# Will this change to a Trainium2 kernel pass its check?

The kernel runs 3 model parts in a row (tinyllama, hgrn, minicpm2) on the 8 cores of one Trainium2 chip. It is written with Tile and Bass and kept as a source tree under src/, which a build step joins into one file. The check builds it, runs it in the instruction-level simulator with the race detector on, and compares the outputs with a reference. The source before the change passes.

## The change

~~~diff
--- a/src/common/boxes.py
+++ b/src/common/boxes.py
@@ -30,6 +30,9 @@
         spare, busy = self.wide[0][(self.turn[0] + 1) % 2], self.wide[1][(self.turn[1] + 1) % 2]
         flat += [spare[0:HALF, 0:n], busy[0:HALF, n // 2 : n + n // 2]]
         return [x.rearrange("p (r f) -> p r f", r=CORES) for x in flat]
+    def spare(self, c):
+        n = CORES * 2 * WIDTH
+        return self.hid[:, c * n : (c + 1) * n].rearrange("p (r j t) -> p r j t", r=CORES, j=2)
     def hidden(self, first, tiles):
         lo, n = first * CORES * WIDTH, tiles * CORES * WIDTH
         return self.hid[:, lo : lo + n].rearrange("p (r i t) -> p r i t", r=CORES, i=tiles)
--- a/src/common/glu.py
+++ b/src/common/glu.py
@@ -15,31 +15,32 @@
             self.banks = [self.kit.bank("acc", [P, 2, t]) for _ in self.tiles]
             self.factors.sums()
         lo, hi = len(self.feed) * n // parts, len(self.feed) * (n + 1) // parts
-        for ps, (first, m) in zip(self.banks, self.tiles):
-            for at, (k, rows, x) in enumerate(self.feed[lo:hi], lo):
+        for ps, first in zip(self.banks, self.tiles):
+            for at, (k, x) in enumerate(self.feed[lo:hi], lo):
                 for half, w in enumerate(self.weights):
-                    nc.tensor.matmul(ps[0:m, half, :], w.at(k, first, m, rows), x, start=at == half == 0, stop=at == len(self.feed) - 1, skip_group_check=True)
+                    done = nc.tensor.matmul(ps[:, half, :], w.at(k, first, P), x, start=at == half == 0, stop=at == len(self.feed) - 1, skip_group_check=True)
         if n == 0:
             self.factors.spread()
+        return done
     def settle(self):
         for i, ps in enumerate(self.banks):
             self.leave(i, ps)
     def tile(self, i):
-        nc, (lo, m), t = self.kit.nc, self.tiles[i], self.hid.shape[-1]
+        nc, lo, t = self.kit.nc, self.tiles[i], self.hid.shape[-1]
         if i == 0:
             self.factors.sums()
         ps = self.kit.bank("acc", [P, 2, t])
         for half, w in enumerate(self.weights):
-            accumulate(nc, ps[0:m, half, :], [(w.at(k, lo, m, rows), x) for k, rows, x in self.feed])
+            accumulate(nc, ps[:, half, :], [(w.at(k, lo, P), x) for k, x in self.feed])
         if i == 0:
             self.factors.spread()
         self.leave(i, ps)
     def leave(self, i, ps):
-        nc, m, t = self.kit.nc, self.tiles[i][1], self.hid.shape[-1]
+        nc, t = self.kit.nc, self.hid.shape[-1]
         both, act = self.kit.glu_work(i)
-        nc.vector.tensor_mul(both[0:m], ps[0:m], self.factors.out[0:m].unsqueeze(1).to_broadcast([m, 2, t]))
-        nc.scalar.activation(act[0:m], both[0:m, 0, :], ACT.Silu)
-        nc.vector.tensor_mul(self.hid[0:m, i, :], act[0:m], both[0:m, 1, :])
+        nc.vector.tensor_mul(both[:], ps[:], self.factors.out[:].unsqueeze(1).to_broadcast([P, 2, t]))
+        nc.scalar.activation(act[:], both[:, 0, :], ACT.Silu)
+        nc.vector.tensor_mul(self.hid[:, i, :], act[:], both[:, 1, :])
         if self.box is not None and i % 2:
             self.kit.line.gather(self.box[:, :, i - 1 : i + 1, :], self.hid[:, i - 1 : i + 1, :])
 class Parts:
@@ -51,11 +52,11 @@
         ps = self.kit.bank("acc", [P, 2, self.hid.shape[-1]])
         for j in range(2):
             col = (2 * s + j) * P
-            self.last = accumulate(self.kit.nc, ps[:, j, :], [(self.w.at(i, col, P, m), self.hid[0:m, i, :]) for i, (_, m) in enumerate(self.tiles)])
+            self.last = accumulate(self.kit.nc, ps[:, j, :], [(self.w.at(i, col, P), self.hid[:, i, :]) for i in range(len(self.tiles))])
         self.evac.copy(self.part[:, s], ps[:])
 def close(kit, got, x1, out):
     nc = kit.nc
-    ps = kit.bank("acc", list(x1.shape))
+    ps = kit.bank("tr", list(x1.shape))
     for r in range(got.shape[1]):
         done = nc.tensor.matmul(ps[:].rearrange("p j t -> p (j t)"), kit.consts.ident[:], got[:, r].rearrange("p j t -> p (j t)"), start=r == 0, stop=r == got.shape[1] - 1)
     nc.vector.tensor_add(out, ps[:], x1)
@@ -73,11 +74,10 @@
             self.ps = self.kit.bank("acc", [P, 2, t])
         for r in range(self.box.shape[1]):
             for i in range(first, min(first + 2, last)):
-                m = self.tiles[i][1]
                 for j in range(2):
                     begin, end = first == r == i == j == 0, r == self.box.shape[1] - 1 and i == last - 1
-                    lhsT = self.w.at(r * last + i, j * P, P, m)
-                    done = nc.tensor.matmul(self.ps[:, j, :], lhsT, self.box[0:m, r, i, :], start=begin, stop=end, skip_group_check=True)
+                    lhsT = self.w.at(r * last + i, j * P, P)
+                    done = nc.tensor.matmul(self.ps[:, j, :], lhsT, self.box[:, r, i, :], start=begin, stop=end, skip_group_check=True)
                     self.arrived.setdefault(first // 2, done)
     def leave(self):
         self.kit.nc.vector.tensor_add(self.out, self.ps[:], self.x1)
--- a/src/common/weights.py
+++ b/src/common/weights.py
@@ -12,9 +12,9 @@
         self.ranges = part_sizes(k, parts)
         self.tiles = tiles or [kit.take(f"{name}.{i}") for i in range(parts)]
         self.place = {kk: (i, kk - a) for i, (a, b) in enumerate(self.ranges) for kk in range(a, b)}
-    def at(self, k, lo, n, p=P):
+    def at(self, k, lo, n):
         i, kk = self.place[k]
-        return self.tiles[i][0:p, kk, lo : lo + n]
+        return self.tiles[i][:, kk, lo : lo + n]
     def loads(self, *sources):
         out = []
         for tile, (a, b) in zip(self.tiles, self.ranges):
--- a/src/hgrn/config.py
+++ b/src/hgrn/config.py
@@ -6,7 +6,7 @@
 CH = 192
 CT = 96
 HID = 512
-HID_TILES = tuple((i * 128, 128) for i in range(4))
+HID_TILES = (0, 128, 256, 384)
 SHIFT = 1.5
 SHARDS = {
     "hgrn_w_y": (None, ALL),
--- a/src/hgrn/ffn.py
+++ b/src/hgrn/ffn.py
@@ -14,7 +14,7 @@
     gx_all, ss_all = kit.kept["h_feed"][c]
     rstd, hid = kit.take(f"h_rstd{c}"), kit.take(f"h_hid{c}")
     factors = norms.Factors(kit, ss_all[0:OWNERS, :], kit.take(f"h_rstd_col{c}"), rstd, D)
-    feed = [(k, P, gx_all[:, k // 2, k % 2, :]) for k in range(KT)]
+    feed = [(k, gx_all[:, k // 2, k % 2, :]) for k in range(KT)]
     return glu.GateUp(kit, feed, kit.kept["h_w_gu"], HID_TILES, factors, hid, box(kit, c))
 def box(kit, c):
     return kit.boxes.hidden(c * len(HID_TILES), len(HID_TILES))
--- a/src/schedule.py
+++ b/src/schedule.py
@@ -80,22 +80,25 @@
     push(h_project.loads(kit) + h_oproj.loads(kit), after=down.last)
 def second_layer(kit):
     push = kit.stream.push
-    up = t_ffn.gate_up(kit, 1).steps()
-    steps.run(up[:3])
+    up = t_ffn.gate_up(kit, 1)
+    wave = up.wave_steps(4)
+    steps.run(wave[:1])
     mark = t_ffn.close(kit, 0)
     h_enter.send(kit, 0)
-    steps.run(up[3:4])
+    push(h_ffn.loads(kit), after=mark)
+    steps.run(wave[1:2])
     h_enter.send_sums(kit, 0)
-    push(h_ffn.loads(kit), after=mark)
-    steps.run(up[4:])
+    steps.run(wave[2:])
+    push(m_cache.key_loads(kit) + m_qkv.loads(kit) + h_ffn.down_loads(kit))
+    ahead = h_project.steps(kit, 0)
+    steps.run(ahead[:4])
     down = t_ffn.down(kit, 1)
     steps.run(down.steps())
     t_ffn.deal(kit, 1)
-    push(m_cache.key_loads(kit) + m_qkv.loads(kit) + h_ffn.down_loads(kit))
-    steps.run(h_project.steps(kit, 0))
+    steps.run(ahead[4:])
+    h_oproj.send(kit, 0)
     t_ffn.close(kit, 1)
     h_enter.send(kit, 1)
-    h_oproj.send(kit, 0)
     h_oproj.run(kit, 0)
     h_enter.send_sums(kit, 1)
     m_cache.turn_keys(kit, Evac(kit.nc), range(0, 3))
@@ -117,14 +120,12 @@
     push = kit.stream.push
     push(m_oproj.loads(kit) + m_ffn.loads(kit), after=m_qkv.run(kit))
     m_attention.scores(kit)
-    for c in range(COUNT):
-        for i in range(2):
-            done.store(c, i, toks[0][c], kit.outs[0])
+    for layer, out in enumerate(kit.outs[:2]):
+        for c in range(COUNT):
+            for i in range(2):
+                done.store(c, i, toks[layer][c], out)
     m_attention.mix(kit)
     m_oproj.run(kit)
-    for c in range(COUNT):
-        for i in range(2):
-            done.store(c, i, toks[1][c], kit.outs[1])
     m_ffn.run(kit)
     m_close.run(kit)
 
--- a/src/tinyllama/config.py
+++ b/src/tinyllama/config.py
@@ -5,7 +5,8 @@
 E = 64
 HID = 704
 OWN = 256
-HID_TILES = ((0, 128), (128, 128), (256, 128), (384, 128), (512, 128), (640, 64))
+HID_TILES = (0, 128, 256, 384, 512, HID - 128)
+REPEATED = 64
 TILES = 3
 SCALE = 0.125
 GU_PARTS = 4
--- a/src/tinyllama/ffn.py
+++ b/src/tinyllama/ffn.py
@@ -3,27 +3,29 @@
 from src.common.stream import Load
 from src.common.types import CORES, P
 from src.common.weights import Weights, rows, zipped
-from src.tinyllama.config import D, GU_PARTS, HID_TILES, KT
+from src.tinyllama.config import D, GU_PARTS, HID, HID_TILES, KT, REPEATED
 def loads(kit):
     kit.kept["t_w_gu"] = pair = [Weights(kit, f"t_w_{name}", KT, GU_PARTS) for name in ("gate", "up")]
     return zipped(*[w.loads((0, rows(kit.ins[f"tinyllama_w_{name}"]))) for w, name in zip(pair, ("gate", "up"))])
 def down_loads(kit):
     kit.kept["t_w_down"] = w = Weights(kit, "t_w_down", len(HID_TILES), len(HID_TILES))
-    src = kit.ins["tinyllama_w_down"]
-    return [Load(tile, ((tile[0:m, 0, :], src[lo : lo + m, :]),)) for tile, (lo, m) in zip(w.tiles, HID_TILES)]
+    src, last = kit.ins["tinyllama_w_down"], w.tiles[-1]
+    kit.nc.gpsimd.memset(last[0:REPEATED], 0.0)
+    loads = [Load(tile, ((tile[:, 0, :], src[lo : lo + P, :]),)) for tile, lo in zip(w.tiles, HID_TILES[:-1])]
+    return loads + [Load(last, ((last[REPEATED:P, 0, :], src[HID - P + REPEATED : HID, :]),))]
 def gate_up(kit, c):
     gx_all, ss_all = kit.kept["t_feed"][c]
     rstd, hid = kit.take(f"t_rstd{c}"), kit.take(f"t_hid{c}")
     factors = norms.Factors(kit, ss_all, kit.take(f"t_rstd_col{c}"), rstd, D)
-    feed = [(2 * r + j, P, gx_all[:, r, j, :]) for r in range(CORES) for j in range(2)]
+    feed = [(2 * r + j, gx_all[:, r, j, :]) for r in range(CORES) for j in range(2)]
     kit.kept.setdefault("t_hid", []).append(hid)
     return glu.GateUp(kit, feed, kit.kept["t_w_gu"], HID_TILES, factors, hid)
 def down(kit, c):
-    part = kit.kept["t_part"] = kit.take(f"t_part{c}")
+    part = kit.kept["t_part"] = kit.boxes.spare(c)
     return glu.Parts(kit, kit.kept["t_hid"][c], kit.kept["t_w_down"], HID_TILES, part, Evac(kit.nc))
 def deal(kit, c):
     got = kit.boxes.next(c)
-    kit.line.scatter(got, kit.kept.pop("t_part")[:])
+    kit.line.scatter(got, kit.kept.pop("t_part"))
     kit.kept.setdefault("t_got", []).append(got)
 def close(kit, c):
     y = kit.take(f"t_y{c}")
--- a/src/tinyllama/plan.py
+++ b/src/tinyllama/plan.py
@@ -1,7 +1,7 @@
 from src.common import weights
 from src.common.arena import Buf, each
 from src.common.chunks import HALF, HALVES, TOKENS, WIDTH
-from src.common.types import BF16, CORES, F32, P
+from src.common.types import BF16, F32, P
 from src.tinyllama.config import D, E, GU_PARTS, HEADS, HID, HID_TILES, KT, OWN, TILES
 PLAN = [
     *[Buf(f"t_x{j}", (P, D), BF16, "start", "start") for j in range(TILES)],
@@ -37,7 +37,6 @@
     *weights.bufs("t_w_gate", KT, HID, GU_PARTS, "start", "t_ffn1"),
     *weights.bufs("t_w_up", KT, HID, GU_PARTS, "start", "t_ffn1"),
     *weights.bufs("t_w_down", len(HID_TILES), D, len(HID_TILES), "start", "h_project"),
-    *each("t_part", (P, CORES, 2, WIDTH), BF16, "t_ffn", "h_project"),
     *each("t_hid", (P, len(HID_TILES), WIDTH), BF16, "t_ffn", "h_project"),
     *each("t_y", (P, 2, WIDTH), BF16, "t_ffn", "m_close"),
 ]
~~~

## Review

The diff moves t_part into kit.boxes.spare(c), a view of boxes.hid in src/common/boxes.py. Question: how large is hid, which other views share its columns, and what do next and the turn counters hand out?

~~~text
$ cat -n src/common/boxes.py | sed -n '1,60p'
1	from src.common.arena import Buf
2	from src.common.chunks import COUNT, HALF, WIDTH
3	from src.common.types import BF16, CORES, F32, P
4	HID_TILES = 8
5	PLAN = [
6	    *[Buf(f"box{c}{i}", (P, CORES * 2 * WIDTH), BF16, "start", "end") for c in range(COUNT) for i in range(2)],
7	    *[Buf(f"row_box{c}{i}", (CORES, WIDTH), F32, "start", "end") for c in range(COUNT) for i in range(2)],
8	    Buf("hid_box", (P, CORES * HID_TILES * WIDTH), BF16, "start", "end"),
9	]
10	class Boxes:
11	    def __init__(self, arena):
12	        self.wide = [[arena.take(f"box{c}{i}") for i in range(2)] for c in range(COUNT)]
13	        self.rows = [[arena.take(f"row_box{c}{i}") for i in range(2)] for c in range(COUNT)]
14	        self.hid = arena.take("hid_box")
15	        self.turn, self.row_turn = [0] * COUNT, [0] * COUNT
16	    def all(self):
17	        pairs = [box for kind in (self.wide, self.rows) for pair in kind for box in pair]
18	        return [box[:] for box in (*pairs, self.hid)]
19	    def next(self, c, width=WIDTH, parts=2):
20	        box = self.wide[c][self.turn[c] % 2]
21	        self.turn[c] += 1
22	        return box[:, 0 : CORES * parts * width].rearrange("p (r j t) -> p r j t", r=CORES, j=parts)
23	    def next_row(self, c):
24	        box = self.rows[c][self.row_turn[c] % 2]
25	        self.row_turn[c] += 1
26	        return box[:]
27	    def outputs(self):
28	        n = CORES * 2 * P
29	        flat = [self.hid[0:HALF, i * n : (i + 1) * n] for i in range(CORES * HID_TILES * WIDTH // n)]
30	        spare, busy = self.wide[0][(self.turn[0] + 1) % 2], self.wide[1][(self.turn[1] + 1) % 2]
31	        flat += [spare[0:HALF, 0:n], busy[0:HALF, n // 2 : n + n // 2]]
32	        return [x.rearrange("p (r f) -> p r f", r=CORES) for x in flat]
33	    def hidden(self, first, tiles):
34	        lo, n = first * CORES * WIDTH, tiles * CORES * WIDTH
35	        return self.hid[:, lo : lo + n].rearrange("p (r i t) -> p r i t", r=CORES, i=tiles)
~~~

The hid_box is P by CORES * 8 * WIDTH, live start to end; hidden(0, 4) covers the first 32 * WIDTH columns per partition, and spare(0), spare(1) are columns 0 to 16 * WIDTH and 16 to 32 * WIDTH, inside it. Hazard A: a peer's hidden gather may land on spare(1) before its scatter has read it. Question, from the schedule hunks: in which order do the phases run?

~~~text
$ cat -n src/schedule.py | sed -n '30,109p'
30	from src.tinyllama import qkv as t_qkv
31	from src.tinyllama import vectors as t_vectors
32	def run(tc, ins, outs):
33	    plan = [*consts.PLAN, *workspace.PLAN, *boxes.PLAN, *outputs.PLAN, *t_plan.PLAN, *h_plan.PLAN, *m_plan.PLAN]
34	    with tc.sbuf_pool(name="arena", bufs=1) as sbuf, tc.psum_pool(name="banks", bufs=1) as psum:
35	        arena = Arena(sbuf, plan)
36	        mail = boxes.Boxes(arena)
37	        kit = Kit(tc, tc.nc, ins, outs, arena, Banks(psum), Stream(tc), mail, Line(tc, mail.all()))
38	        with tc.manual_schedule(engines={PE, POOL}):
39	            first_loads(kit)
40	            first_layer(kit)
41	            second_layer(kit)
42	            third_layer(kit)
43	def first_loads(kit):
44	    push = kit.stream.push
45	    push(t_embed.loads(kit))
46	    kit.start()
47	    t_embed.small_loads(kit)
48	    push(t_qkv.loads(kit))
49	    kit.find_core()
50	    push(t_oproj.loads(kit))
51	def first_layer(kit):
52	    push = kit.stream.push
53	    t_embed.run(kit)
54	    t_qkv.double_key(kit)
55	    t_qkv.run(kit)
56	    late = t_ffn.loads(kit)
57	    push(late[:6])
58	    t_vectors.add(kit)
59	    h_vectors.add(kit)
60	    m_setup.vectors(kit)
61	    t_attention.start(kit)
62	    t_attention.scores(kit, 0)
63	    t_attention.scores(kit, 1)
64	    t_attention.mix(kit, 0)
65	    t_attention.scores(kit, 2)
66	    t_attention.mix(kit, 1)
67	    t_oproj.send(kit, 0)
68	    t_attention.mix(kit, 2)
69	    t_oproj.send(kit, 1)
70	    kit.vectors.finish()
71	    h_project.biases(kit)
72	    m_setup.matrices(kit)
73	    for c in range(COUNT):
74	        mark = t_oproj.run(kit, c)
75	    push(late[6:] + t_ffn.down_loads(kit), after=mark)
76	    steps.run(t_ffn.gate_up(kit, 0).wave_steps(4))
77	    down = t_ffn.down(kit, 0)
78	    steps.run(down.steps())
79	    t_ffn.deal(kit, 0)
80	    push(h_project.loads(kit) + h_oproj.loads(kit), after=down.last)
81	def second_layer(kit):
82	    push = kit.stream.push
83	    up = t_ffn.gate_up(kit, 1).steps()
84	    steps.run(up[:3])
85	    mark = t_ffn.close(kit, 0)
86	    h_enter.send(kit, 0)
87	    steps.run(up[3:4])
88	    h_enter.send_sums(kit, 0)
89	    push(h_ffn.loads(kit), after=mark)
90	    steps.run(up[4:])
91	    down = t_ffn.down(kit, 1)
92	    steps.run(down.steps())
93	    t_ffn.deal(kit, 1)
94	    push(m_cache.key_loads(kit) + m_qkv.loads(kit) + h_ffn.down_loads(kit))
95	    steps.run(h_project.steps(kit, 0))
96	    t_ffn.close(kit, 1)
97	    h_enter.send(kit, 1)
98	    h_oproj.send(kit, 0)
99	    h_oproj.run(kit, 0)
100	    h_enter.send_sums(kit, 1)
101	    m_cache.turn_keys(kit, Evac(kit.nc), range(0, 3))
102	    steps.run(h_project.steps(kit, 1))
103	    h_oproj.send(kit, 1)
104	    push(m_cache.value_loads(kit), after=kit.kept["h_arrived"])
105	    steps.run(h_ffn.gate_up(kit, 0).steps())
106	    h_oproj.run(kit, 1)
107	    m_setup.blanks(kit)
108	    m_qkv.double(kit)
109	    m_cache.turn_keys(kit, Evac(kit.nc), range(3, 12))
~~~

In the glu.py hunks close changes its bank kind from acc to tr, and in the schedule hunk second_layer now uses wave_steps, as first_layer already does: how do wave_steps, wave and Down take banks, and which stay held between steps?

~~~text
$ cat -n src/common/glu.py | sed -n '1,80p'
1	from src.common import norms
2	from src.common.matmul import accumulate
3	from src.common.types import ACT, P
4	class GateUp:
5	    def __init__(self, kit, feed, weights, tiles, factors, hid, box=None):
6	        self.kit, self.feed, self.weights, self.tiles, self.factors, self.hid = kit, feed, weights, tiles, factors, hid
7	        self.box = box
8	    def steps(self):
9	        return [lambda i=i: self.tile(i) for i in range(len(self.tiles))]
10	    def wave_steps(self, parts):
11	        return [*[lambda n=n: self.wave(n, parts) for n in range(parts)], self.settle]
12	    def wave(self, n, parts):
13	        nc, t = self.kit.nc, self.hid.shape[-1]
14	        if n == 0:
15	            self.banks = [self.kit.bank("acc", [P, 2, t]) for _ in self.tiles]
16	            self.factors.sums()
17	        lo, hi = len(self.feed) * n // parts, len(self.feed) * (n + 1) // parts
18	        for ps, (first, m) in zip(self.banks, self.tiles):
19	            for at, (k, rows, x) in enumerate(self.feed[lo:hi], lo):
20	                for half, w in enumerate(self.weights):
21	                    nc.tensor.matmul(ps[0:m, half, :], w.at(k, first, m, rows), x, start=at == half == 0, stop=at == len(self.feed) - 1, skip_group_check=True)
22	        if n == 0:
23	            self.factors.spread()
24	    def settle(self):
25	        for i, ps in enumerate(self.banks):
26	            self.leave(i, ps)
27	    def tile(self, i):
28	        nc, (lo, m), t = self.kit.nc, self.tiles[i], self.hid.shape[-1]
29	        if i == 0:
30	            self.factors.sums()
31	        ps = self.kit.bank("acc", [P, 2, t])
32	        for half, w in enumerate(self.weights):
33	            accumulate(nc, ps[0:m, half, :], [(w.at(k, lo, m, rows), x) for k, rows, x in self.feed])
34	        if i == 0:
35	            self.factors.spread()
36	        self.leave(i, ps)
37	    def leave(self, i, ps):
38	        nc, m, t = self.kit.nc, self.tiles[i][1], self.hid.shape[-1]
39	        both, act = self.kit.glu_work(i)
40	        nc.vector.tensor_mul(both[0:m], ps[0:m], self.factors.out[0:m].unsqueeze(1).to_broadcast([m, 2, t]))
41	        nc.scalar.activation(act[0:m], both[0:m, 0, :], ACT.Silu)
42	        nc.vector.tensor_mul(self.hid[0:m, i, :], act[0:m], both[0:m, 1, :])
43	        if self.box is not None and i % 2:
44	            self.kit.line.gather(self.box[:, :, i - 1 : i + 1, :], self.hid[:, i - 1 : i + 1, :])
45	class Parts:
46	    def __init__(self, kit, hid, w_down, tiles, part, evac):
47	        self.kit, self.hid, self.w, self.tiles, self.part, self.evac = kit, hid, w_down, tiles, part, evac
48	    def steps(self):
49	        return [lambda s=s: self.owner(s) for s in range(self.part.shape[1])]
50	    def owner(self, s):
51	        ps = self.kit.bank("acc", [P, 2, self.hid.shape[-1]])
52	        for j in range(2):
53	            col = (2 * s + j) * P
54	            self.last = accumulate(self.kit.nc, ps[:, j, :], [(self.w.at(i, col, P, m), self.hid[0:m, i, :]) for i, (_, m) in enumerate(self.tiles)])
55	        self.evac.copy(self.part[:, s], ps[:])
56	def close(kit, got, x1, out):
57	    nc = kit.nc
58	    ps = kit.bank("acc", list(x1.shape))
59	    for r in range(got.shape[1]):
60	        done = nc.tensor.matmul(ps[:].rearrange("p j t -> p (j t)"), kit.consts.ident[:], got[:, r].rearrange("p j t -> p (j t)"), start=r == 0, stop=r == got.shape[1] - 1)
61	    nc.vector.tensor_add(out, ps[:], x1)
62	    return done
63	class Down:
64	    def __init__(self, kit, box, w_down, tiles, x1, out):
65	        self.kit, self.box, self.w, self.tiles, self.x1, self.out = kit, box, w_down, tiles, x1, out
66	        self.arrived = {}
67	    def steps(self):
68	        pairs = range(0, len(self.tiles), 2)
69	        return [*[lambda i=i: self.pair(i) for i in pairs], self.leave]
70	    def pair(self, first):
71	        nc, t, last = self.kit.nc, self.out.shape[-1], len(self.tiles)
72	        if first == 0:
73	            self.ps = self.kit.bank("acc", [P, 2, t])
74	        for r in range(self.box.shape[1]):
75	            for i in range(first, min(first + 2, last)):
76	                m = self.tiles[i][1]
77	                for j in range(2):
78	                    begin, end = first == r == i == j == 0, r == self.box.shape[1] - 1 and i == last - 1
79	                    lhsT = self.w.at(r * last + i, j * P, P, m)
80	                    done = nc.tensor.matmul(self.ps[:, j, :], lhsT, self.box[0:m, r, i, :], start=begin, stop=end, skip_group_check=True)
~~~

The glu lines show that wave 0 takes one acc bank per tile, so six, and holds them until settle, while close today takes acc. Hazard B: with close on tr between waves, bank slots may be short or may wrap. Question, following kit.bank: how many slots do acc and tr have, and do they share memory?

~~~text
$ cat -n src/common/banks.py | sed -n '1,40p'
1	from concourse import mybir
2	BANK_BYTES = 2048
3	RINGS = {"acc": (0, 1, 2, 3, 4, 5), "wide": (0, 2, 4), "tr": (6, 7)}
4	class Banks:
5	    def __init__(self, pool):
6	        self.pool, self.turn, self.count = pool, dict.fromkeys(RINGS, 0), 0
7	    def take(self, ring, shape, dtype=mybir.dt.float32):
8	        bank = RINGS[ring][self.turn[ring] % len(RINGS[ring])]
9	        self.turn[ring] += 1
10	        self.count += 1
11	        return self.pool.tile(list(shape), dtype, name=f"{ring}{self.count}", offset=bank * BANK_BYTES)
~~~

The glu lines also showed every w.at call there passing a fourth argument, rows or m, for a parameter that the diff removes. Hazards C and D: a caller still passing that argument, or still unpacking pairs of HID_TILES; and other bank users between the waves. Question: where in src are at, bank, HID_TILES, GateUp and t_part used?

~~~text
$ grep -rnE '\.at\(|bank\(|HID_TILES|glu\.|t_part' src
src/minicpm2/config.py:13:HID_TILES = 4
src/minicpm2/close.py:8:    ps = kit.bank("wide", [B, KT, P], dtype=BF16)
src/minicpm2/plan.py:4:from src.minicpm2.config import B, CACHE_PARTS, D, E, G, HEADS, HID, HID_TILES, KT, PAIRS, PAST, POS_TILES
src/minicpm2/plan.py:16:    Buf("m_w_down", (P, HID_TILES, D), BF16, "h_close", "m_ffn"),
src/minicpm2/plan.py:42:    Buf("m_both", (P, 2, HID_TILES, B), F32, "m_ffn", "m_ffn"),
src/minicpm2/plan.py:43:    Buf("m_act", (P, HID_TILES, B), F32, "m_ffn", "m_ffn"),
src/minicpm2/plan.py:44:    Buf("m_hid", (P, HID_TILES, B), BF16, "m_ffn", "m_ffn"),
src/minicpm2/attention.py:7:    s = kit.bank("wide", [HEADS, 1024])
src/minicpm2/attention.py:14:    ps = kit.bank("tr", [P, POS_TILES + 1, HEADS], dtype=BF16)
src/minicpm2/attention.py:25:    ps = kit.bank("acc", [P, 3, HEADS])
src/minicpm2/ffn.py:6:from src.minicpm2.config import B, D, HID, HID_TILES, KT
src/minicpm2/ffn.py:7:STARTS = [*range(0, (HID_TILES - 1) * P, P), HID - P]
src/minicpm2/ffn.py:8:SKIP = (HID_TILES - 1) * P - STARTS[-1]
src/minicpm2/ffn.py:13:    kit.nc.gpsimd.memset(w_down[0:SKIP, HID_TILES - 1, :], 0.0)
src/minicpm2/ffn.py:14:    src, full = kit.ins["minicpm2_w_down"], (HID_TILES - 1) * P
src/minicpm2/ffn.py:18:        Load(w_down, ((w_down[:, 0 : HID_TILES - 1, :], rows(src[0:full, :])), (w_down[SKIP:P, HID_TILES - 1, :], src[full:HID, :]))),
src/minicpm2/ffn.py:27:    sums = kit.bank("acc", [B, 1])
src/minicpm2/ffn.py:31:    pair = [kit.bank("acc", [P, HID_TILES, B]) for _ in range(2)]
src/minicpm2/ffn.py:34:            accumulate(nc, ps[:, i, :], [(w.at(k, lo, P), gx[:, k, :]) for k in range(KT)])
src/minicpm2/ffn.py:38:        nc.vector.tensor_mul(both[:, half], ps[:], rstd[:].unsqueeze(1).to_broadcast([P, HID_TILES, B]))
src/minicpm2/ffn.py:45:    ps = kit.bank("acc", [P, KT, B])
src/minicpm2/ffn.py:47:        accumulate(nc, ps[:, m, :], [(w_down[:, i, m * P : (m + 1) * P], hid[:, i, :]) for i in range(HID_TILES)])
src/minicpm2/cache.py:20:        ps = kit.bank("tr", [P, POS_TILES, P], dtype=BF16)
src/minicpm2/cache.py:23:                nc.tensor.transpose(ps[E * half : E * half + E, j, :], keys.at(2 * i + half, j * E, E), kit.consts.ident[:])
src/minicpm2/qkv.py:32:    ps = kit.bank("acc", [B, 1])
src/minicpm2/qkv.py:39:    raw, turned = kit.take("m_raw"), kit.bank("acc", [P, G + 1, B])
src/minicpm2/qkv.py:40:    ps = kit.bank("acc", [P, G + 1, B])
src/minicpm2/qkv.py:60:    ps = kit.bank("acc", [B, E])
src/minicpm2/qkv.py:63:    rep = kit.bank("acc", [v_rep.shape[0], P])
src/minicpm2/oproj.py:12:    one = kit.bank("acc", [E, B * G])
src/minicpm2/oproj.py:15:    ps = kit.bank("acc", [P, KT, B])
src/minicpm2/oproj.py:24:    ps = kit.bank("acc", [P, KT, B])
src/common/kit.py:28:    def bank(self, ring, shape, **kw):
src/common/outputs.py:11:        ps = self.kit.bank("tr", [HALF, HALVES, 2, P], dtype=BF16)
src/common/consts.py:49:        ps = self.kit.bank("tr", [P, P], dtype=BF16)
src/common/rope.py:11:    ps = kit.bank("tr", [P, tiles, P], dtype=BF16)
src/common/rope.py:19:        turned = kit.bank("acc", [P, out.shape[-1]])
src/common/boxes.py:4:HID_TILES = 8
src/common/boxes.py:8:    Buf("hid_box", (P, CORES * HID_TILES * WIDTH), BF16, "start", "end"),
src/common/boxes.py:29:        flat = [self.hid[0:HALF, i * n : (i + 1) * n] for i in range(CORES * HID_TILES * WIDTH // n)]
(85 lines in all)
~~~

acc rotates over banks 0 to 5 and tr over 6 and 7, so the six wave tiles hold all of acc until settle, and close on tr leaves them alone; any acc taken between wave 0 and settle would wait on banks that settle has yet to read. The list was cut off. Question: which hgrn, tinyllama and common lines take banks, and from which ring?

~~~text
$ grep -rnE '^[^#]*(kit|self\.kit)\.bank\("(acc|tr|wide)", (\[P, (2|1|C|W|t)|\[1|\[C|\[H|list|\[[a-z])|def (send|send_sums|sums|spread|steps)\(' src
src/minicpm2/attention.py:7:    s = kit.bank("wide", [HEADS, 1024])
src/minicpm2/qkv.py:63:    rep = kit.bank("acc", [v_rep.shape[0], P])
src/common/outputs.py:11:        ps = self.kit.bank("tr", [HALF, HALVES, 2, P], dtype=BF16)
src/common/rope.py:11:    ps = kit.bank("tr", [P, tiles, P], dtype=BF16)
src/common/glu.py:8:    def steps(self):
src/common/glu.py:15:            self.banks = [self.kit.bank("acc", [P, 2, t]) for _ in self.tiles]
src/common/glu.py:31:        ps = self.kit.bank("acc", [P, 2, t])
src/common/glu.py:48:    def steps(self):
src/common/glu.py:51:        ps = self.kit.bank("acc", [P, 2, self.hid.shape[-1]])
src/common/glu.py:58:    ps = kit.bank("acc", list(x1.shape))
src/common/glu.py:67:    def steps(self):
src/common/glu.py:73:            self.ps = self.kit.bank("acc", [P, 2, t])
src/common/norms.py:17:    ps = kit.bank("tr", [1, row.shape[-1]])
src/common/norms.py:24:    def sums(self):
src/common/norms.py:26:        ps = kit.bank("tr", [n, parts])
src/common/norms.py:31:    def spread(self):
src/common/norms.py:33:def spread(kit, col, out):
src/tinyllama/attention.py:30:    out = kit.bank("acc", [P, 2, P])
src/tinyllama/embed.py:20:        ps = kit.bank("acc", [P, 2, TILES, P], dtype=BF16)
src/tinyllama/oproj.py:14:def send(kit, c):
src/tinyllama/oproj.py:22:    ps = kit.bank("acc", [P, 2, t])
src/hgrn/project.py:14:def steps(kit, c):
src/hgrn/project.py:29:    ps = banks[m, i] = kit.bank("acc", [CT, factors.out.shape[-1]])
src/hgrn/enter.py:4:def send(kit, c):
src/hgrn/enter.py:14:def send_sums(kit, c):
src/hgrn/oproj.py:12:def send(kit, c):
src/hgrn/oproj.py:20:    ps = kit.bank("acc", [P, 2, t])
~~~

That list shows hgrn taking acc banks in project.py and oproj.py. Hazards C and D stay open. Question: in src/hgrn, which lines take a bank, use w.at, HID_TILES, glu or the enter sums?

~~~text
$ grep -rnE '\.at\(|bank\(|HID_TILES|glu\.|def |Sums|sums' src/hgrn
src/hgrn/config.py:9:HID_TILES = tuple((i * 128, 128) for i in range(4))
src/hgrn/project.py:6:def loads(kit):
src/hgrn/project.py:9:def biases(kit):
src/hgrn/project.py:14:def steps(kit, c):
src/hgrn/project.py:25:def group(kit, m, i, gy_all, factors, banks):
src/hgrn/project.py:28:        factors.sums()
src/hgrn/project.py:29:    ps = banks[m, i] = kit.bank("acc", [CT, factors.out.shape[-1]])
src/hgrn/project.py:30:    kit.kept["h_arrived"] = accumulate(kit.nc, ps[:], [(w.at(k, i * CH + m * CT, CT), gy_all[:, k // 2, k % 2, :]) for k in range(KT)])
src/hgrn/project.py:33:def scan(kit, c, m, ps, rstd, mixT):
src/hgrn/plan.py:5:from src.hgrn.config import CH, CT, D, HID, HID_TILES, KT, OWN
src/hgrn/plan.py:12:    *weights.bufs("h_w_down", CORES * len(HID_TILES), OWN, 1, "h_project", "h_close"),
src/hgrn/plan.py:28:    *each("h_hid", (P, len(HID_TILES), WIDTH), BF16, "h_ffn", "h_close"),
src/hgrn/vectors.py:2:def add(kit):
src/hgrn/enter.py:4:def send(kit, c):
src/hgrn/enter.py:14:def send_sums(kit, c):
src/hgrn/enter.py:16:    norms.square_sums(kit, [sq[:, j, :] for j in range(2)], ss[:])
src/hgrn/ffn.py:5:from src.hgrn.config import D, HID_TILES, KT, OWN, OWNERS
src/hgrn/ffn.py:6:def loads(kit):
src/hgrn/ffn.py:9:def down_loads(kit):
src/hgrn/ffn.py:11:    kit.kept["h_w_down"] = Weights(kit, "h_w_down", CORES * len(HID_TILES), 1, [tile])
src/hgrn/ffn.py:13:def gate_up(kit, c):
src/hgrn/ffn.py:18:    return glu.GateUp(kit, feed, kit.kept["h_w_gu"], HID_TILES, factors, hid, box(kit, c))
src/hgrn/ffn.py:19:def box(kit, c):
src/hgrn/ffn.py:20:    return kit.boxes.hidden(c * len(HID_TILES), len(HID_TILES))
src/hgrn/ffn.py:21:def down(kit, c):
src/hgrn/ffn.py:24:    return glu.Down(kit, box(kit, c), kit.kept["h_w_down"], HID_TILES, kit.kept["h_x1"][c][:], y[:])
src/hgrn/oproj.py:8:def loads(kit):
src/hgrn/oproj.py:12:def send(kit, c):
src/hgrn/oproj.py:16:def run(kit, c):
src/hgrn/oproj.py:20:    ps = kit.bank("acc", [P, 2, t])
src/hgrn/oproj.py:30:    norms.square_sums(kit, [sq[:, j, :] for j in range(2)], ss[:])
~~~

The hgrn list shows that h_project takes acc banks per group in project.py and keeps them in banks. Hazard E: the split at ahead[:4] puts eight down owners, each taking acc, between steps, and a gate bank may be held across them. Question: what is in the first four steps, and does each bank get its last read there?

~~~text
$ cat -n src/hgrn/project.py | sed -n '1,65p'
1	from src.common import norms
2	from src.common.matmul import accumulate
3	from src.common.types import ACT, ALU
4	from src.common.weights import Weights, rows
5	from src.hgrn.config import CH, CT, D, KT, OWNERS, SHIFT
6	def loads(kit):
7	    kit.kept["h_w_yuf"] = w = Weights(kit, "h_w_yuf", KT, 1)
8	    return w.loads(*[(i * CH, rows(kit.ins[f"hgrn_w_{name}"])) for i, name in enumerate("yuf")])
9	def biases(kit):
10	    half = kit.take("h_half_bias")
11	    c = kit.vectors.at["h_b_f"]
12	    kit.nc.vector.tensor_scalar(half[:], kit.vectors.cols[0:CT, c : c + 2], SHIFT, 0.5, ALU.add, ALU.mult)
13	    kit.kept["h_half_bias"] = half
14	def steps(kit, c):
15	    gy_all, ss_all = kit.kept["h_in"][c]
16	    rstd, mixT = kit.take(f"h_rstd0{c}"), kit.take(f"h_mixT{c}")
17	    factors = norms.Factors(kit, ss_all[0:OWNERS, :], kit.take(f"h_rstd0_col{c}"), rstd, D)
18	    kit.kept.setdefault("h_mixT", []).append(mixT)
19	    banks = {}
20	    out = []
21	    for m in range(2):
22	        out += [lambda m=m, i=i: group(kit, m, i, gy_all, factors, banks) for i in (2, 1, 0)]
23	        out.append(lambda m=m: scan(kit, c, m, [banks.pop((m, i)) for i in range(3)], rstd, mixT))
24	    return out
25	def group(kit, m, i, gy_all, factors, banks):
26	    w = kit.kept["h_w_yuf"]
27	    if m == 0 and i == 2:
28	        factors.sums()
29	    ps = banks[m, i] = kit.bank("acc", [CT, factors.out.shape[-1]])
30	    kit.kept["h_arrived"] = accumulate(kit.nc, ps[:], [(w.at(k, i * CH + m * CT, CT), gy_all[:, k // 2, k % 2, :]) for k in range(KT)])
31	    if m == 0 and i == 2:
32	        factors.spread()
33	def scan(kit, c, m, ps, rstd, mixT):
34	    nc = kit.nc
35	    pre, side, keep, lose, feed = (kit.arena.again(f"h_{name}{m}") for name in ("pre", "side", "keep", "lose", "feed"))
36	    trail = kit.take(f"h_trail{m}_{c}")
37	    for i in range(3):
38	        nc.vector.tensor_mul(pre[:, i, :], ps[i][:], rstd[0:CT])
39	    nc.scalar.activation(side[:, 0], pre[:, 0, :], ACT.Silu)
40	    nc.scalar.activation(keep[:, 0], pre[:, 2, :], ACT.Tanh, bias=kit.kept["h_half_bias"][:, m : m + 1], scale=0.5)
41	    nc.vector.tensor_scalar(lose[:, 0], keep[:, 0], -0.5, 0.5, ALU.mult, ALU.add)
42	    nc.vector.tensor_scalar(keep[:, 0], keep[:, 0], 0.5, 0.5, ALU.mult, ALU.add)
43	    nc.vector.scalar_tensor_tensor(feed[:, 0], pre[:, 1, :], kit.vectors.col("h_b_u", m, CT), lose[:, 0], ALU.add, ALU.mult)
44	    before = kit.kept.get(f"h_state{m}")
45	    start = 0.0 if before is None else before[:, 0, -1:]
46	    nc.vector.tensor_tensor_scan(trail[:, 0], keep[:, 0], feed[:, 0], start, ALU.mult, ALU.add)
47	    kit.kept[f"h_state{m}"] = trail
48	    nc.vector.tensor_mul(mixT[:, m, :], trail[:, 0], side[:, 0])
~~~

The hgrn list also showed square_sums in the enter sums, and gate_up in src/hgrn/ffn.py. Question: what does line define?

~~~text
$ grep -rnE . src/common/line.py
grep: src/common/line.py: No such file or directory
~~~

There is no src/common/line.py. The project lines close E: ahead[:4] is groups 2, 1, 0 and the scan for m 0, which reads the three acc banks. Question, from kit.line in the diff: where are Line, gather, scatter and the store defined, and which at calls in src still pass a fourth argument?

~~~text
$ grep -rnE 'class Line|def (gather|scatter|share|store|deal|collect|again|take)\(|\.at\([^()]*,[^()]*,[^()]*,|OWNERS =|import.* Line|glu\.|HID_TILES\[|hid_box|boxes\.(outputs|hidden|spare)' src
src/minicpm2/config.py:16:OWNERS = 6
src/schedule.py:6:from src.common.exchange import Line
src/common/kit.py:26:    def take(self, name):
src/common/outputs.py:7:        self.kit, self.places = kit, kit.boxes.outputs()
src/common/outputs.py:17:    def store(self, c, i, tok, out):
src/common/arena.py:58:    def take(self, name):
src/common/arena.py:61:    def again(self, name):
src/common/banks.py:7:    def take(self, ring, shape, dtype=mybir.dt.float32):
src/common/boxes.py:8:    Buf("hid_box", (P, CORES * HID_TILES * WIDTH), BF16, "start", "end"),
src/common/boxes.py:14:        self.hid = arena.take("hid_box")
src/common/exchange.py:7:class Line:
src/common/exchange.py:13:    def gather(self, dst, src, pattern=SPREAD):
src/common/exchange.py:15:    def scatter(self, dst, src, pattern=DEAL):
src/common/workspace.py:12:    def take(self):
src/common/glu.py:21:                    nc.tensor.matmul(ps[0:m, half, :], w.at(k, first, m, rows), x, start=at == half == 0, stop=at == len(self.feed) - 1, skip_group_check=True)
src/common/glu.py:33:            accumulate(nc, ps[0:m, half, :], [(w.at(k, lo, m, rows), x) for k, rows, x in self.feed])
src/common/glu.py:54:            self.last = accumulate(self.kit.nc, ps[:, j, :], [(self.w.at(i, col, P, m), self.hid[0:m, i, :]) for i, (_, m) in enumerate(self.tiles)])
src/common/glu.py:79:                    lhsT = self.w.at(r * last + i, j * P, P, m)
src/tinyllama/ffn.py:20:    return glu.GateUp(kit, feed, kit.kept["t_w_gu"], HID_TILES, factors, hid)
src/tinyllama/ffn.py:23:    return glu.Parts(kit, kit.kept["t_hid"][c], kit.kept["t_w_down"], HID_TILES, part, Evac(kit.nc))
src/tinyllama/ffn.py:24:def deal(kit, c):
src/tinyllama/ffn.py:31:    return glu.close(kit, kit.kept["t_got"][c], kit.kept["t_x1"][c][:], y[:])
src/hgrn/config.py:4:OWNERS = 6
src/hgrn/ffn.py:18:    return glu.GateUp(kit, feed, kit.kept["h_w_gu"], HID_TILES, factors, hid, box(kit, c))
src/hgrn/ffn.py:20:    return kit.boxes.hidden(c * len(HID_TILES), len(HID_TILES))
src/hgrn/ffn.py:24:    return glu.Down(kit, box(kit, c), kit.kept["h_w_down"], HID_TILES, kit.kept["h_x1"][c][:], y[:])
~~~

C is closed: the four-argument at calls are in glu.py lines 21, 33, 54 and 79, which the diff all rewrites, and the HID_TILES users passed to glu are the tinyllama and hgrn ones. Line is in src/common/exchange.py. Question for hazard A: on which queue and waits do scatter and gather go, and what orders a peer's write to hid_box?

~~~text
$ cat -n src/common/exchange.py | sed -n '1,50p'
1	from src.common.types import CORES
2	CHIP = [list(range(CORES))]
3	MOVES = 48
4	SPREAD = "R p j t -> S p R j t"
5	DEAL = "R p S j t -> S p R j t"
6	ROWS = "R p t -> S (R p) t"
7	class Line:
8	    def __init__(self, tc, boxes):
9	        self.tc = tc
10	        with tc.collective(replica_groups=CHIP, shared_outs=boxes, sems=MOVES, stream="line") as self.cc:
11	            self.cc.wait_entry_barrier(synchronizes=boxes)
12	            self.free = list(self.cc.sems)
13	    def gather(self, dst, src, pattern=SPREAD):
14	        self._move(dst, src, repeat=pattern)
15	    def scatter(self, dst, src, pattern=DEAL):
16	        self._move(dst, src, rearrange=pattern)
17	    def _move(self, dst, src, **form):
18	        sem = self.free.pop(0)
19	        inc = self.cc.remote_dma_broadcast_einops(dst, src, remote_sem=sem, **form)
20	        self.cc.wait_inc(sem, inc, acquire=[dst])
~~~

Gather and scatter share the stream "line", each followed by a wait_inc on its own semaphore that acquires dst; these lines alone do not order a peer's write to hid_box behind this core's scatter, so A stays open. Hazard F from the schedule hunk: layer 1 stores now precede mix and m_oproj. Question: what do the outputs store, its places and toks use, and where is m_attention's tr bank?

~~~text
$ grep -rnE 'outputs\.py|done\b.*(store|turn|=)|toks|places|line\.(gather|scatter)|copy\(tok|dma.*(tok|out)|m_attention\.|out\[|boxes\.next|^def spread|\[n, |ring' src
src/minicpm2/close.py:13:    nc.vector.tensor_copy(tok[:, 0:half], flat[:, 0:half])
src/minicpm2/close.py:14:    nc.scalar.copy(tok[:, half:D], flat[:, half:D])
src/minicpm2/close.py:15:    nc.sync.dma_start(out=kit.outs[2][:, :], in_=tok[:])
src/minicpm2/ffn.py:44:    last, got = kit.take("m_last"), kit.boxes.next(0, B, KT)
src/minicpm2/ffn.py:49:    kit.line.gather(got, last[:])
src/minicpm2/qkv.py:23:    x = kit.boxes.next(COUNT - 1, B)
src/minicpm2/qkv.py:24:    kit.line.gather(x, kit.kept["h_y"][COUNT - 1][:, :, WIDTH - B : WIDTH])
src/minicpm2/oproj.py:11:    w, mix, part, got = kit.kept.pop("m_w_o"), kit.take("m_mix"), kit.take("m_part"), kit.boxes.next(COUNT - 1, B, KT)
src/minicpm2/oproj.py:19:    kit.line.gather(got, part[:])
src/schedule.py:115:    done = Outputs(kit)
src/schedule.py:116:    toks = [[done.turn(layer, c, kit.kept[name][c]) for c in range(COUNT)] for layer, name in enumerate(("t_y", "h_y"))]
src/schedule.py:119:    m_attention.scores(kit)
src/schedule.py:122:            done.store(c, i, toks[0][c], kit.outs[0])
src/schedule.py:123:    m_attention.mix(kit)
src/schedule.py:127:            done.store(c, i, toks[1][c], kit.outs[1])
src/common/kit.py:23:        self.glu_ring = Ring(self.arena, "glu_both", "glu_act")
src/common/kit.py:28:    def bank(self, ring, shape, **kw):
src/common/kit.py:29:        return self.banks.take(ring, shape, **kw)
src/common/kit.py:35:        return self.glu_ring.take()
src/common/outputs.py:7:        self.kit, self.places = kit, kit.boxes.outputs()
src/common/outputs.py:15:        nc.scalar.copy(tok[:], ps[:].rearrange("p i j f -> p i (j f)"))
src/common/outputs.py:18:        got, owners = self.places.pop(0), out.shape[-1] // (2 * P)
src/common/outputs.py:19:        self.kit.line.gather(got, tok[:, i, :], "R p f -> S p R f")
src/common/outputs.py:21:        self.kit.nc.sync.dma_start(out=out[lo : lo + HALF, :].rearrange("p (r f) -> p r f", r=owners), in_=got[:, 0:owners, :])
src/common/banks.py:7:    def take(self, ring, shape, dtype=mybir.dt.float32):
src/common/banks.py:8:        bank = RINGS[ring][self.turn[ring] % len(RINGS[ring])]
src/common/banks.py:9:        self.turn[ring] += 1
src/common/banks.py:11:        return self.pool.tile(list(shape), dtype, name=f"{ring}{self.count}", offset=bank * BANK_BYTES)
src/common/stream.py:12:        self.ring = [tc.alloc_semaphore(f"stream{i}") for i in range(RING)]
src/common/stream.py:15:            sem = self.ring[self.turn % RING]
src/common/stream.py:17:            with self.tc.tile_critical(name=f"load{self.turn}", done={(sem, 16 * len(load.moves)): [load.tile[:]]}) as section:
src/common/stream.py:19:                    self.nc.sync.dma_start(out=out, in_=src).then_inc(sem, 16)
src/common/stream.py:23:        self.nc.sync.dma_start(out=out, in_=src)
src/common/rope.py:10:        nc.gpsimd.tensor_copy(tok[:, :, copy, :], tok[:, :, 0, :])
src/common/rope.py:14:    nc.vector.tensor_copy(out[:], ps[:].rearrange("p j t -> p (j t)"))
src/common/matmul.py:4:        done = nc.tensor.matmul(out, lhsT, rhs, start=first and i == 0, stop=last and i == len(pairs) - 1)
src/common/matmul.py:10:        nc.tensor.matmul(out[:, lo:hi], x, ident[0:n, 0:n], start=False, stop=last and i == len(tiles) - 1)
src/common/glu.py:40:        nc.vector.tensor_mul(both[0:m], ps[0:m], self.factors.out[0:m].unsqueeze(1).to_broadcast([m, 2, t]))
src/common/glu.py:44:            self.kit.line.gather(self.box[:, :, i - 1 : i + 1, :], self.hid[:, i - 1 : i + 1, :])
src/common/glu.py:60:        done = nc.tensor.matmul(ps[:].rearrange("p j t -> p (j t)"), kit.consts.ident[:], got[:, r].rearrange("p j t -> p (j t)"), start=r == 0, stop=r == got.shape[1] - 1)
(67 lines in all)
~~~

The last lines show that each store is a line gather into a place popped in order, and that m_qkv and m_oproj use next(COUNT - 1) and m_ffn next(0); the lines did not show where m_attention holds tr, so that part of F stays open. No line read makes a hazard fire. Question for the check: does the changed kernel pass on all outputs, with no race and no wait cycle?

## Verdict

1. The change moves t_part into hid_box, closes on tr, runs the second gate_up in waves, splits h_project around down(1), makes the last tinyllama tile overlap with 64 zeroed w_down rows, and advances layer 1 stores.
2. Heaviest risk: hidden(0, 4) covers 32 * WIDTH columns, which hold spare(0) and spare(1). A private t_part guarded this before. Now exchange.py:18-20 gives each move its semaphore and a wait_inc that acquires dst; schedule.py:92-105 puts the scatter before later exchanges and the hidden gather. A peer likely cannot gather before the scatter has arrived everywhere.
3. Banks: wave 0 holds acc 0 to 5 (glu.py:15, banks.py:3). The close moves to 6 and 7, where norms.py:17 and 26 also take banks, so it does not wait on settle.
4. Split: project.py:22-23 makes ahead[:4] three groups and their scan, so no project bank is held across down(1).
5. Interfaces: the four-argument at calls are glu.py:21, 33, 54, 79, all rewritten. Tile 576 repeats 64 hidden rows, and zero weights cancel them.
6. Stores: places are popped in the same order (outputs.py:18); boxes.py:30 picks a box of each pair by turn, and m_oproj and m_ffn likely take the other boxes.
7. Open: arena placement for the earlier pushes, the memset's order against its load, and the tr bank of m_attention. They weigh little; likely a pass.

Forecast: passes.

## The check

~~~text
tile_stack_tinyllama_hgrn_minicpm2.py: 46 modules, 1465 lines
Relative error of output 0 in the simulator: 4.787e-03
Relative error of output 1 in the simulator: 6.384e-03
Relative error of output 2 in the simulator: 6.167e-03
1 passed
~~~

## What the pass rests on

The check passed on the three outputs, with relative errors from 4.787e-03 to 6.384e-03 and no race reported. The choice examined is the bank ring of close: wave 0 takes the six acc banks, settle is what reads them, and close(0) sits between wave 0 and wave 1 in the schedule hunk. Question: with close back on acc, can the kernel still be ordered?

The tr ring in glu.close keeps the close of chunk 0 off banks 0 to 5, which wave 0 of chunk 1 took for its six tiles. With close on acc, its tile wants bank 0, held by the first wave tile until settle reads it. Settle needs waves 1 to 3, and their matmuls stand behind the close matmuls on PE, whose order is manual. The close waits for a slot whose release waits for the close, so Tile's scheduler should refuse the kernel at the build as a deadlock on a tile slot.

~~~diff
--- a/src/common/glu.py
+++ b/src/common/glu.py
@@ -56,7 +56,7 @@
         self.evac.copy(self.part[:, s], ps[:])
 def close(kit, got, x1, out):
     nc = kit.nc
-    ps = kit.bank("tr", list(x1.shape))
+    ps = kit.bank("acc", list(x1.shape))
     for r in range(got.shape[1]):
         done = nc.tensor.matmul(ps[:].rearrange("p j t -> p (j t)"), kit.consts.ident[:], got[:, r].rearrange("p j t -> p (j t)"), start=r == 0, stop=r == got.shape[1] - 1)
     nc.vector.tensor_add(out, ps[:], x1)
~~~

Likely a deadlock at the build: Tile's scheduler should report that the acc tile of the close waits for a tile slot held by a wave tile of gate_up, and the 8 cores should never run.

~~~text
tile_stack_tinyllama_hgrn_minicpm2.py: 46 modules, 1465 lines
E   concourse.bass_interp.DeadlockException: Deadlock detected!
E   Tile h_w_down.0_1454 (needed by I-3242, InstRemoteWaitInc from src/common/stream.py:17) is waiting for a slot of tag 'offset=123392 bytes=16384 bufs=1 align_bytes=32' of pool 'arena' (bufs=1); live tiles on the bytes of that tag's free slots: t_w_gate.1_435, t_w_gate.2_436.
E   Tile m_w_gate.0_2563 (needed by I-3257, InstRemoteWaitInc from src/common/stream.py:17) is waiting for a slot of tag 'offset=68608 bytes=11520 bufs=1 align_bytes=32' of pool 'arena' (bufs=1); live tiles on the bytes of that tag's free slots: h_w_o_1163, h_w_up.0_1259.
E   Tile m_w_o_2562 (needed by I-3252, InstRemoteWaitInc from src/common/stream.py:17) is waiting for a slot of tag 'offset=111936 bytes=9216 bufs=1 align_bytes=32' of pool 'arena' (bufs=1); live tiles on the bytes of that tag's free slots: h_w_yuf.0_1162.
E   Tile m_w_once_1453 (needed by I-3237, InstRemoteWaitInc from src/common/stream.py:17) is waiting for a slot of tag 'offset=100416 bytes=7680 bufs=1 align_bytes=32' of pool 'arena' (bufs=1); live tiles on the bytes of that tag's free slots: t_w_down.3_772, t_w_down.4_773, t_w_down.5_774.
E   Tile acc77_1241 (needed by I-1242, InstMatmult from src/common/glu.py:61) is waiting for a slot of tag 'offset=0 bytes=2048 bufs=1 align_bytes=32' of pool 'banks' (bufs=1); all of that tag's slots are held by acc69_1177.
E   Tile m_k_sb.0_1449 (needed by I-3217, InstRemoteWaitInc from src/common/stream.py:17) is waiting for a slot of tag 'offset=168960 bytes=3840 bufs=1 align_bytes=32' of pool 'arena' (bufs=1); live tiles on the bytes of that tag's free slots: t_rstd1_1174.
E   If the tiles on a line above must be live at the same time, raise bufs= for their tag or give some of them another tag.
E   If tiles on the same bytes must be live at the same time, give one of them other bytes, for example with offset= or a larger ring window.
Core 0 deadlocked waiting for tile slot h_w_down.0_1454 (space=SB, bytes=2097152, tag=Some("offset=123392 bytes=16384 bufs=1 align_bytes=32_arena_95")) in I-3242
Core 0 deadlocked waiting for tile slot m_w_gate.0_2563 (space=SB, bytes=1474560, tag=Some("offset=68608 bytes=11520 bufs=1 align_bytes=32_arena_95")) in I-3257
Core 0 deadlocked waiting for tile slot m_w_o_2562 (space=SB, bytes=1179648, tag=Some("offset=111936 bytes=9216 bufs=1 align_bytes=32_arena_95")) in I-3252
Core 0 deadlocked waiting for tile slot m_w_once_1453 (space=SB, bytes=983040, tag=Some("offset=100416 bytes=7680 bufs=1 align_bytes=32_arena_95")) in I-3237
Core 0 deadlocked waiting for tile slot acc77_1241 (space=PSUM, bytes=262144, tag=Some("offset=0 bytes=2048 bufs=1 align_bytes=32_banks_98")) in I-1242
Core 0 deadlocked waiting for tile slot m_k_sb.0_1449 (space=SB, bytes=491520, tag=Some("offset=168960 bytes=3840 bufs=1 align_bytes=32_arena_95")) in I-3217
(cores stuck: [0]; every core's waits and its program are in check.log)
1 failed
~~~

## Why

In the changed kernel, wave 0 of gate_up for chunk 1 takes the six acc banks (src/common/glu.py, src/common/banks.py), and t_ffn.close(kit, 0) comes before waves 1 to 3 and before settle, which reads those banks. PE is under manual_schedule, so those waves stand behind the close. On tr, the close needs none of the six. With its ring put back to acc, the scheduler refused the build: acc77, needed by glu.py:61, waited for offset 0, held by acc69. The runs isolate this choice alone, not the sharing of hid_box, the zeroed w_down rows or the earlier stores. In these runs, a close on acc between wave 0 and settle deadlocked, while a close on tr there, or on acc between the per-tile steps of the earlier source, passed.

Read before the verdict: src/common/boxes.py:1-60, src/schedule.py:30-109, src/common/glu.py:1-80, src/common/banks.py:1-40, src/hgrn/project.py:1-65, src/common/exchange.py:1-50.
